# Will this change to a Trainium2 kernel pass its check?

The kernel runs 3 model parts in a row (pythia410, gru, glmedge) on the 8 cores of one Trainium2 chip. It is written with Tile and Bass and kept as a source tree under src/, which a build step joins into one file. The check builds it, runs it in the instruction-level simulator with the race detector on, and compares the outputs with a reference. The source before the change passes.

## The change

~~~diff
--- a/src/tuning.py
+++ b/src/tuning.py
@@ -1,10 +1,10 @@
 SLACK = 0.08
-BASE = (-1.0, 10.0, 20.0, 30.0, 40.0, 49.0, 60.0, 70.0, 83.0, 87.0)
-NORMALIZE, QKV, HIDDEN, ATTEND, PARTS, OWN, FINISH = -16.0, 5.0, 18.0, 2.0, 20.0, 15.0, 24.0
+BASE = (-31.0, 13.3, 23.1, 29.0, 44.0, 41.0, 66.0, 81.0, 101.0, 85.0)
+NORMALIZE, QKV, HIDDEN, ATTEND, PARTS, OWN, FINISH = 15.0, 10.0, 31.0, -27.0, 19.0, 15.0, 22.0
 CAUTION, HASTE = 2.0, 0.2
-STEP = -8.0
-UNITS = (29.0, -4.0, 85.0, 12.1)
-GLM = 60.0
-PIECES = 3.0
-TOKENS = 0.0
+STEP = 5.0
+UNITS = (36.5, -0.5, 79.0, 96.1)
+GLM = 38.6
+PIECES = 17.0
+TOKENS = -52.0
 
~~~

## Review

The change alters constants in src/tuning.py alone: BASE, the phase offsets except OWN, STEP, UNITS, GLM, PIECES and TOKENS. Which lines of src/ read these names, and in what role, such as priority, size or count?

~~~text
$ grep -rnE '\b(SLACK|BASE|NORMALIZE|QKV|HIDDEN|ATTEND|PARTS|OWN|FINISH|CAUTION|HASTE|STEP|UNITS|GLM|PIECES|TOKENS|tuning)\b' src
src/gru/config.py:7:UNITS = STEPS // PAIR
src/gru/config.py:8:OWN = 16
src/gru/tail.py:7:from src.tuning import CAUTION, HASTE
src/gru/tail.py:9:    return HASTE if u == c.UNITS - 1 else CAUTION
src/gru/tail.py:13:    rows = kit.outs[0][kit.own(2 * u * P, 2 * c.OWN), :].rearrange("(i two) f -> i two f", two=2)[:, 1, :]
src/gru/cell.py:5:from src.tuning import HASTE
src/gru/cell.py:68:    yield from kit.exchange.slices(("g_state", i), new[:], after=piece.end, caution=HASTE)
src/gru/loads.py:31:    pieces = v("b_mdown").rearrange("(c f) -> c f", f=P)[:, None, :].to_broadcast([8, c.OWN, P])
src/schedule.py:15:from src import tuning as t
src/schedule.py:20:        rank = t.BASE[b]
src/schedule.py:21:        kit.spawn(project.normalize(kit, st, b), rank + t.NORMALIZE)
src/schedule.py:22:        kit.spawn(project.qkv(kit, st, b), rank + t.QKV)
src/schedule.py:23:        kit.spawn(hidden.hidden(kit, st, b), rank + t.HIDDEN)
src/schedule.py:24:        kit.spawn(attend.attend(kit, st, b, rank + t.ATTEND), rank + t.ATTEND)
src/schedule.py:25:        kit.spawn(output.parts(kit, st, b), rank + t.PARTS)
src/schedule.py:26:        kit.spawn(output.own_rows(kit, st, b), rank + t.OWN)
src/schedule.py:27:        kit.spawn(output.finish(kit, st, b), t.STEP if b < g.STEPS else rank + t.FINISH)
src/schedule.py:41:        kit.spawn(cell.drive(kit, st, i), t.STEP)
src/schedule.py:42:        kit.spawn(cell.step(kit, st, i), t.STEP)
src/schedule.py:43:    for u in range(g.UNITS):
src/schedule.py:44:        rank = t.UNITS[u]
src/schedule.py:49:    st = e_loads.start(kit, t.GLM - t.PIECES)
src/schedule.py:51:    kit.spawn(query.blank(kit, st), t.GLM)
src/schedule.py:53:        kit.spawn(e_attend.flip_keys(kit, st, n), t.GLM)
src/schedule.py:62:        yield from e_output.parts(kit, st, mix_t, x, t.GLM)
src/schedule.py:64:    kit.spawn(front(), t.GLM)
src/schedule.py:78:        keys += [(n, u) for u in range(g.UNITS) for n in ("g_mixed", "g_rows")] + [("g_scatter", u) for u in range(g.UNITS - 1)]
src/common/weave.py:2:from src.tuning import SLACK
src/common/weave.py:82:            _, start, i, engine, us = min((self.tasks[i].rank, s, i, e, us) for s, e, us, i in starts if s <= first + SLACK)
src/common/exchange.py:5:from src.tuning import CAUTION
src/common/exchange.py:36:    def scatter(self, key, src, after=None, until=(), caution=CAUTION):
src/common/exchange.py:38:    def parts(self, key, src, after=None, until=(), caution=CAUTION):
src/common/exchange.py:40:    def gather(self, key, src, after=None, until=(), caution=CAUTION):
src/common/exchange.py:43:    def slices(self, key, src, after=None, until=(), caution=CAUTION):
src/common/exchange.py:45:    def split(self, key, src, after=None, until=(), caution=CAUTION):
src/memory.py:36:    for u in range(g.UNITS):
src/pythia410/config.py:1:TOKENS = 1280
src/pythia410/config.py:9:OWN = 16
src/pythia410/output.py:8:from src.tuning import CAUTION, HASTE
src/pythia410/output.py:11:    return HASTE if b in (0, 6, 7) else CAUTION
(55 lines in all)
~~~

Apart from TOKENS, the changed constants appear in src/schedule.py as ranks or terms of ranks, and src/common/weave.py picks the task of lowest rank within SLACK. How does src/schedule.py spawn the tasks, and which other orders does it set?

~~~text
$ cat -n src/schedule.py | sed -n '1,80p'
1	from src import memory
2	from src.common.kit import Kit
3	from src.common.types import BF16, F32, P
4	from src.common.weave import Do
5	from src.glmedge import attend as e_attend
6	from src.glmedge import config as e
7	from src.glmedge import loads as e_loads
8	from src.glmedge import output as e_output
9	from src.glmedge import query
10	from src.gru import cell, tail
11	from src.gru import config as g
12	from src.gru import loads as g_loads
13	from src.pythia410 import attend, hidden, loads, output, project
14	from src.pythia410 import config as p
15	from src import tuning as t
16	REPORT = True
17	def pythia410(kit):
18	    st = loads.start(kit, 0)
19	    for b in range(p.BLOCKS):
20	        rank = t.BASE[b]
21	        kit.spawn(project.normalize(kit, st, b), rank + t.NORMALIZE)
22	        kit.spawn(project.qkv(kit, st, b), rank + t.QKV)
23	        kit.spawn(hidden.hidden(kit, st, b), rank + t.HIDDEN)
24	        kit.spawn(attend.attend(kit, st, b, rank + t.ATTEND), rank + t.ATTEND)
25	        kit.spawn(output.parts(kit, st, b), rank + t.PARTS)
26	        kit.spawn(output.own_rows(kit, st, b), rank + t.OWN)
27	        kit.spawn(output.finish(kit, st, b), t.STEP if b < g.STEPS else rank + t.FINISH)
28	def warm_up(kit):
29	    piece = yield Do({"PE": 4.0}, until=("c_ones",), take=("bank",))
30	    acc = kit.bank(piece.slots[0], [P, P], F32)
31	    for i in range(60):
32	        kit.nc.tensor.matmul(acc[:], lhsT=kit.consts.ones[:], rhs=kit.consts.ones[:], start=True, stop=True)
33	    yield Do({"ACT": 0.3})
34	    junk = kit.new("p_mix", [P, P], BF16)
35	    kit.nc.scalar.copy(junk[:], acc[:])
36	    kit.give(*piece.slots)
37	def gru(kit):
38	    st = g_loads.start(kit, 1.0)
39	    st.states = kit.states
40	    for i in range(g.STEPS):
41	        kit.spawn(cell.drive(kit, st, i), t.STEP)
42	        kit.spawn(cell.step(kit, st, i), t.STEP)
43	    for u in range(g.UNITS):
44	        rank = t.UNITS[u]
45	        kit.spawn(tail.residual(kit, st, u), rank)
46	        kit.spawn(tail.mixed(kit, st, u), rank)
47	        kit.spawn(tail.mlp(kit, st, u), rank)
48	def glmedge(kit):
49	    st = e_loads.start(kit, t.GLM - t.PIECES)
50	    st.kt = {}
51	    kit.spawn(query.blank(kit, st), t.GLM)
52	    for n in range(e.HALF // 4):
53	        kit.spawn(e_attend.flip_keys(kit, st, n), t.GLM)
54	    x = lambda: kit.exchange.slots["g_final", 0][0][0 : e.SEQS, :]
55	    def front():
56	        yield from query.normalize(kit, st, x, (("g_final", 0), "e_matrices", "e_pick"))
57	        yield from query.project(kit, st)
58	        heads = yield from query.turn(kit, st)
59	        yield from query.place(kit, st, heads)
60	        weight = yield from e_attend.weights(kit, st)
61	        mix_t = yield from e_attend.mix(kit, st, weight)
62	        yield from e_output.parts(kit, st, mix_t, x, t.GLM)
63	        yield from e_output.finish(kit, st)
64	    kit.spawn(front(), t.GLM)
65	def run(tc, ins, outs):
66	    kit = Kit(tc, ins, outs, memory.ROWS, memory.RINGS)
67	    kit.mean_of_pieces, sixteen = kit.new("c_mean", [P, P], F32), kit.new("c_sixteen", [P, 16], BF16)
68	    with kit.exchange.opened(memory.swapped(kit)), tc.manual_schedule():
69	        kit.spawn(kit.consts.stage(), -20.0)
70	        kit.spawn(kit.consts.row_sum("c_wholes", sixteen), 14)
71	        kit.spawn(kit.consts.piece_mean(kit.mean_of_pieces, sixteen), 15)
72	        kit.spawn(kit.find_core(), 0.15)
73	        kit.spawn(warm_up(kit), 0.0)
74	        pythia410(kit)
75	        gru(kit)
76	        glmedge(kit)
77	        keys = [("p_scatter", b) for b in range(p.BLOCKS - 1)] + [("g_state", i) for i in range(g.STEPS)]
78	        keys += [(n, u) for u in range(g.UNITS) for n in ("g_mixed", "g_rows")] + [("g_scatter", u) for u in range(g.UNITS - 1)]
79	        kit.spawn(kit.exchange.settle((*keys, ("p_out", p.BLOCKS - 2)), keys), 99)
80	        end = kit.weave.run()
~~~

The grep shows src/memory.py reading UNITS of the GRU at line 36. Where are the tiles placed, and which tiles share bytes with which others over time?

~~~text
$ cat -n src/memory.py | sed -n '1,42p'
1	from src.common.types import BF16, F32, P
2	from src.glmedge import config as e
3	from src.glmedge import plan as e_plan
4	from src.gru import config as g
5	from src.gru import plan as g_plan
6	from src.pythia410 import config as p
7	from src.pythia410 import plan as p_plan
8	COMMON = {
9	    "c_minus_half": (4, 1),
10	    "f_gain": (32, 3),
11	    "c_ones": (256, 1),
12	    "c_zeros": (256, 1),
13	    "c_identity": (256, 1),
14	    "c_first": (256, 1),
15	    "c_middle": (256, 1),
16	    "c_mask": (256, 1),
17	    "c_mask_t": (256, 1),
18	    "c_total": (512, 2),
19	    "c_wholes": (64, 1),
20	    "c_sixteen": (32, 1),
21	    "c_flipped": (256, 1),
22	    "c_mean": (512, 1),
23	}
24	SCATTERS = p_plan.ROWS["p_scatter"][1]
25	ROWS = {**COMMON, **p_plan.ROWS, **g_plan.ROWS, **e_plan.ROWS}
26	RINGS = {**p_plan.RINGS, **g_plan.RINGS, **e_plan.RINGS}
27	def swapped(kit):
28	    wide = lambda name, slot: kit.new(name, [P, p.WIDTH], BF16, slot)[:]
29	    pieces = lambda name, slot: kit.new(name, [P, 8, P], BF16, slot)[:]
30	    parts = [pieces("p_scatter", i) for i in range(SCATTERS)]
31	    rows = [(("p_scatter", b), parts[b % SCATTERS]) for b in range(p.BLOCKS)]
32	    rows += [(("p_gather", b), wide("p_gather", b)) for b in range(p.BLOCKS)]
33	    states = [kit.new("g_state", [P, g.TILES, g.PAIR, g.ROWS], BF16, i) for i in range(2)]
34	    rows += [(("g_state", i), states[i // 2 % 2][:, :, i % 2, :]) for i in range(g.STEPS)]
35	    twice = {"g_rows": [wide("g_rows", i) for i in range(2)], "g_scatter": [pieces("g_scatter", i) for i in range(2)]}
36	    for u in range(g.UNITS):
37	        rows.append((("g_mixed", u), kit.new("g_mixed", [P, P], F32, u)[:]))
38	        rows += [((n, u), tiles[u % 2]) for n, tiles in twice.items()]
39	        rows.append((("g_final", u), wide("g_final", u)))
40	    swap = kit.new("e_swap", [P, 8, e.SHARE], BF16)
41	    kit.states = states
42	    return rows + [("e_split", swap[0 : e.HALF, :, :]), ("e_final", swap[64 : 64 + e.SEQS, :, :])]
~~~

The grep shows that line 82 of src/common/weave.py chooses by rank. What do weave.py lines 79 to 98 do when no task can start?

~~~text
$ cat -n src/common/weave.py | sed -n '75,98p'
75	    def run(self):
76	        while self.tasks:
77	            starts = [(*self._start(task), i) for i, task in enumerate(self.tasks)]
78	            first = min(starts)[0]
79	            if first >= LATE:
80	                waits = [(t.rank, t.do.costs, [k for k in t.do.until if k not in self.posted], t.do.take) for t in self.tasks]
81	                raise RuntimeError(f"nothing can go on: {waits}")
82	            _, start, i, engine, us = min((self.tasks[i].rank, s, i, e, us) for s, e, us, i in starts if s <= first + SLACK)
83	            task, taken = self.tasks[i], []
84	            for ring in task.do.take:
85	                slot = min(self.rings[ring], key=lambda s: (s.time, s.index))
86	                self.rings[ring].remove(slot)
87	                taken.append(slot)
88	            self.now = self.free[engine] = Moment(start + us, engine)
89	            self.log.append((engine, start, self.now, task.rank, task.stage.__name__))
90	            own, other = self.now, None
91	            if task.do.behind:
92	                begins = [(max(self.free.get(e, START), start + late), us, e) for e, (late, us) in task.do.behind.items()]
93	                begin, us, other = min(begins, key=lambda x: x[0] + x[1])
94	                self.now = self.free[other] = Moment(begin + us, other)
95	                self.log.append((other, begin, self.now, task.rank, task.stage.__name__))
96	            task.last = self.now
97	            self._advance(task, Piece(engine, own, taken, other))
98	        return self.now
~~~

src/memory.py places p_scatter by block modulo SCATTERS. Which rows of src/pythia410/plan.py overlay each other, and which rings guard them?

~~~text
$ cat -n src/pythia410/plan.py | sed -n '1,42p'
1	ROWS = {
2	    "p_qkv": (6144, 1),
3	    "p_up": (8192, 1),
4	    "p_out": (2048, 1),
5	    "p_down": (8192, 1),
6	    "p_gains": (16, 4),
7	    "p_bias_qkv": (768, 1),
8	    "p_bias_up": (1024, 1),
9	    "p_bias_sum": (512, 1),
10	    "p_turn": (320, 2),
11	    "p_x": (2048, 2),
12	    "p_hat": (2048, 1),
13	    "p_hat_t": (2048, 2),
14	    "p_ln_stats": (48, 2),
15	    "p_ln_mean": (8, 4),
16	    "p_ln_spread": (4, 4),
17	    "p_ln_scale": (4, 4),
18	    "p_heads": (512, 3),
19	    "p_part": (256, 4),
20	    "p_k": (5120, 1),
21	    "p_q": (512, 3),
22	    "p_v": (2600, 1),
23	    "p_max": (24, 4),
24	    "p_negmax": (4, 4),
25	    "p_exp": (5120, 2),
26	    "p_qkv_raw": (6144, 1, "p_down", 0),
27	    "p_turn_raw": (2048, 2, "p_exp", 0),
28	    "p_recip": (8, 4),
29	    "p_mix": (256, 2),
30	    "p_mix_t": (256, 3),
31	    "p_gelu": (2048, 2),
32	    "p_hid": (1024, 2),
33	    "p_send": (2048, 2),
34	    "p_raw": (1024, 2, "p_send", 0),
35	    "p_bias_part": (256, 2, "p_send", 1),
36	    "p_own_x": (256, 2),
37	    "p_own_xb": (512, 2),
38	    "p_own": (256, 3),
39	    "p_scatter": (2048, 3),
40	    "p_gather": (2048, 10),
41	}
42	RINGS = {name: ROWS[name][1] for name in ("p_x", "p_hat", "p_hat_t", "p_exp", "p_q", "p_mix_t", "p_gelu", "p_hid", "p_send", "p_own_x", "p_own_xb", "p_own")}
~~~

The schedule spawns the Pythia loads with rank 0 and uses ten blocks. What do the loads of src/pythia410/loads.py wait on, and where does TOKENS of the tuning file act?

~~~text
$ cat -n src/pythia410/loads.py | sed -n '1,80p'
1	from types import SimpleNamespace
2	from src.common import costs, fold
3	from src.common.types import ALU, BF16, F32, P
4	from src.common.weave import Do
5	from src.pythia410 import config as c
6	from src.pythia410 import plan
7	from src.tuning import BASE, TOKENS
8	def start(kit, rank):
9	    ins, stream = kit.ins, kit.stream
10	    st = SimpleNamespace(x={}, hat_t={}, hid={}, mix_t={}, q={}, xb={})
11	    w = lambda n: ins["pythia410_" + n][:, :]
12	    v = lambda n: ins["pythia410_" + n][:]
13	    tokens(kit, st, 0, rank)
14	    raw_qkv, load = stream.wide("p_qkv_raw", [w("w_q"), w("w_k"), w("w_v")], c.TILES, P)
15	    stream.add(rank, "w_qk", *load[0:2])
16	    stream.add(rank, "w_v", load[2], queue="ACT")
17	    small, loads = {}, []
18	    for name in ("g_a", "b_a", "g_m", "b_m"):
19	        small[name], load = stream.column("p_gains", v(name), c.TILES)
20	        loads += load
21	    b_qkv, load = stream.row("p_raw", [v("b_q"), v("b_k"), v("b_v")], P)
22	    loads += load
23	    b_up, load = stream.row("p_raw", [v("b_up")], c.HIDDEN_TILES * P)
24	    stream.add(rank, "p_small", *loads, *load)
25	    raw_up, load = stream.wide("p_up_raw", [w("w_up")], c.TILES, c.HIDDEN_TILES * P)
26	    tokens(kit, st, 1, rank + 0.05)
27	    stream.add(rank + 0.1, "w_up", *load, queue="ACT")
28	    turn_tables(kit, st, rank + 0.2)
29	    st.qkv = kit.new("p_qkv", [P, 3, c.TILES, P], BF16)
30	    st.up = kit.new("p_up", [P, c.TILES, c.HIDDEN_TILES * P], BF16)
31	    st.bias_qkv, st.bias_up = (kit.new(n, [P, s], BF16) for n, s in (("p_bias_qkv", 3 * P), ("p_bias_up", c.HIDDEN_TILES * P)))
32	    raw, scaled = (lambda t: lambda j: t[:, :, j, :])(raw_qkv), lambda j: st.qkv[:, :, j, :]
33	    kit.spawn(fold.scale(kit, "qkv", scaled, raw, small["g_a"], ("w_qk", "w_v", "p_small")), rank)
34	    kit.spawn(fold.bias(kit, "qkv", st.bias_qkv, raw, small["b_a"], b_qkv[:], ("w_qk", "w_v", "p_small")), rank)
35	    raw, scaled = lambda j: raw_up[:, 0, j, :], lambda j: st.up[:, j, :]
36	    kit.spawn(fold.scale(kit, "up", scaled, raw, small["g_m"], ("w_up", "p_small")), rank + 1.5)
37	    kit.spawn(fold.bias(kit, "up", st.bias_up, raw, small["b_m"], b_up[:], ("w_up", "p_small")), rank + 3)
38	    folded = ("qkv", ("qkv", "bias"))
39	    st.out = kit.new("p_out", [P, 1, c.WIDTH], BF16)
40	    st.down = kit.new("p_down", [P, c.HIDDEN_TILES, c.WIDTH], BF16)
41	    rows = w("w_down").rearrange("(j p) n -> p j n", p=P)
42	    both = [lambda: (st.out, st.out[:, 0, :], w("w_o")), lambda: (st.down, st.down[:], rows)]
43	    stream.add(rank + 0.4, "w_down", *both, until=folded, queue="ACT", piece=2048)
44	    tokens(kit, st, 2, rank + 0.3)
45	    row_biases(kit, st, rank + 0.5)
46	    for b in range(3, c.BLOCKS):
47	        tokens(kit, st, b, BASE[b] - TOKENS)
48	    buffers(kit, st)
49	    return st
50	def tokens(kit, st, b, rank):
51	    def load(slot):
52	        st.x[b] = kit.new("p_x", [P, c.WIDTH], BF16, slot), slot
53	        return st.x[b][0], st.x[b][0][:], kit.ins["pythia410_x"][b * P : (b + 1) * P, :]
54	    kit.stream.add(rank, ("x", b), load, queue="ACT", ring="p_x", late=costs.MARGIN if b > 2 else 0.0)
55	def turn_tables(kit, st, rank):
56	    nc, raw = kit.nc, [kit.new("p_turn_raw", [c.BLOCKS, P, c.TURN], BF16) for _ in range(2)]
57	    names = ("pythia410_cos", "pythia410_sin")
58	    loads = [lambda t=t, n=n: (t, t[:], kit.ins[n][:, :].rearrange("(b p) n -> b p n", p=P)) for t, n in zip(raw, names)]
59	    kit.stream.add(rank, "p_turn_raw", *loads)
60	    st.turn = [kit.new("p_turn", [P, c.BLOCKS, 2, c.TURN], BF16) for _ in range(2)]
61	    def flip():
62	        piece = yield Do({"PE": costs.pe(10, 16)}, until=("p_turn_raw", "c_identity"), take=("bank",))
63	        ps = kit.bank(piece.slots[0], [P, 2, c.TURN, 16], BF16)
64	        for t in range(2):
65	            for i in range(c.TURN):
66	                nc.tensor.transpose(ps[:, t, i, 0 : c.BLOCKS], raw[t][:, :, i], kit.consts.identity[0 : c.BLOCKS, 0 : c.BLOCKS])
67	        yield Do({"DVE": 4 * costs.dve(80)})
68	        for t, signs in enumerate(((1.0, 1.0), (-1.0, 1.0))):
69	            for half, sign in enumerate(signs):
70	                src = ps[:, t, :, 0 : c.BLOCKS].rearrange("p i b -> p b i")
71	                nc.vector.tensor_scalar(st.turn[t][:, :, half, :], src, sign, None, ALU.mult)
72	        kit.give(*piece.slots)
73	        kit.post("turn")
74	    kit.spawn(flip(), rank)
75	def row_biases(kit, st, rank):
76	    parts, loads = [kit.new("p_bias_part", [P, P], BF16) for _ in range(2)], []
77	    for part, name in zip(parts, ("b_o", "b_down")):
78	        src = kit.ins["pythia410_" + name][:].rearrange("(c f) -> c f", f=P)[:, None, :].to_broadcast([8, c.OWN, P])
79	        loads.append(lambda part=part, src=src: (part, part[:], src))
80	    kit.stream.add(rank, "p_bias_parts", *loads)
~~~

The schedule runs output.parts, own_rows and finish per block, with finish on STEP for the early blocks. Which tiles and sends does src/pythia410/output.py touch, and under which keys?

~~~text
$ cat -n src/pythia410/output.py | sed -n '1,43p'
1	from src.common import costs
2	from src.common.project import rows_out
3	from src.common.types import ALU, BF16, F32, P
4	from src.common.sums import add_parts
5	from src.common.weave import Do, Moment
6	from src.pythia410 import config as c
7	from src.pythia410 import plan
8	from src.tuning import CAUTION, HASTE
9	BUFFERS = plan.ROWS["p_scatter"][1]
10	def caution(b):
11	    return HASTE if b in (0, 6, 7) else CAUTION
12	def parts(kit, st, b):
13	    def terms():
14	        mix_t, hid = st.mix_t[b][0], st.hid[b][0]
15	        return [(mix_t[:], st.out[:, 0, :], [mix_t, st.out])] + [(hid[:, i, :], st.down[:, i, :], [hid, st.down]) for i in range(c.HIDDEN_TILES)]
16	    send, slot = yield from rows_out(kit, "p_send", terms, 5, (("mix", b), ("hid", b), "w_down"))
17	    kit.give(st.mix_t.pop(b)[1], st.hid.pop(b)[1])
18	    kit.post(("parts", b))
19	    if b >= BUFFERS:
20	        yield from kit.exchange.observe(("p_gather", b - BUFFERS))
21	    yield from kit.exchange.parts(("p_scatter", b), send[:], until=(("parts", b),), caution=caution(b))
22	    kit.give(slot)
23	    kit.post(("p_sent", b))
24	def own_rows(kit, st, b):
25	    piece = yield Do({"SP": costs.ISSUE}, until=("pid",), take=("p_own_x",))
26	    x = kit.new("p_own_x", [P, P], BF16, piece.slots[0])
27	    kit.stream.load([(x, x[:], kit.ins["pythia410_x"][kit.own(b * P, c.OWN), :].rearrange("i (c f) -> c i f", f=P))])
28	    last = yield Do({"POOL": costs.pool(P)}, after=Moment(piece.end + costs.LATENCY), until=("p_bias_sum",), take=("p_own_xb",))
29	    out = kit.new("p_own_xb", [P, P], F32, last.slots[0])
30	    kit.nc.gpsimd.tensor_tensor(out[:], x[:], st.bias_sum[:], ALU.add)
31	    kit.give(*piece.slots)
32	    st.xb[b] = out, last.slots[0]
33	    kit.post(("xb", b))
34	def finish(kit, st, b):
35	    key = ("p_gather", b)
36	    own, slot = yield from add_parts(kit, ("p_scatter", b), 0.5, lambda: st.xb[b][0][:], "p_own", (("xb", b),))
37	    kit.give(st.xb.pop(b)[1])
38	    yield from kit.exchange.gather(key, own[:], caution=caution(b))
39	    kit.give(slot)
40	    yield Do({"SP": costs.ISSUE}, until=(key,))
41	    kit.stream.store(kit.outs[0][b * P : (b + 1) * P, :], kit.exchange.slots[key][0])
42	    kit.post(("p_out", b))
43	    kit.post(("stored", b), costs.LATENCY)
~~~

weave.py raises only when nothing can start. New BASE puts block 5 (41.0) before 4 (44.0) and 9 (85.0) before 8 (101.0). Hazards: unwritten keys, rings held in another order, p_scatter slots overwritten. What does src/pythia410/attend.py wait for?

~~~text
$ cat -n src/pythia410/attend.py | sed -n '1,80p'
1	from src.common import costs
2	from src.common.types import ACT, ALU, AXIS, BF16, F32, P
3	from src.common.weave import Countdown, Do
4	from src.pythia410 import config as c
5	def maxima(kit, st, b, rank):
6	    nc, keys, consts, end = kit.nc, (b + 1) * P, kit.consts, None
7	    chunks = [(at, min(512, keys - at)) for at in range(0, keys, 512)]
8	    top = kit.new("p_max", [P, c.HEADS, 3], F32)
9	    left = Countdown(kit, ("max", b), c.HEADS * len(chunks))
10	    def reduce(ps, slots, h, i, after):
11	        yield Do({"DVE": costs.dve(ps.shape[1])}, after=after)
12	        nc.vector.tensor_reduce(top[:, h, i : i + 1], ps[:], AXIS.X, ALU.max)
13	        kit.give(*slots)
14	        left.one_done()
15	    for h in range(c.HEADS):
16	        for i, (at, n) in enumerate(chunks):
17	            last = at + n == keys
18	            piece = yield Do({"PE": costs.pe(n) + last * costs.pe(P)}, until=(("qk", b), "c_masks"), take=("bank",), after=end)
19	            ps, q = kit.bank(piece.slots[0], [P, n], F32), st.q[b][0]
20	            def scores():
21	                one = nc.tensor.matmul(ps[:], lhsT=q[:, h, :], rhs=st.k[:, h, at : at + n], start=True, stop=not last)
22	                if last:
23	                    one = nc.tensor.matmul(ps[:, n - P :], lhsT=consts.identity[:], rhs=consts.mask[:], start=False, stop=True)
24	                return one
25	            kit.sections.fill(scores, [q, st.k, ps] + [consts.identity, consts.mask] * last)
26	            kit.spawn(reduce(ps, piece.slots, h, i, piece.end), rank)
27	            end = piece.end
28	    yield Do({"DVE": 0.16}, until=(("max", b),))
29	    low = kit.new("p_negmax", [P, c.HEADS], BF16)
30	    nc.vector.tensor_reduce(low[:], top[:, :, 0 : len(chunks)], AXIS.X, ALU.max, negate=True)
31	    return low
32	def shift(kit, st, b, low):
33	    nc, row = kit.nc, slice(c.HEAD, c.HEAD + 1)
34	    piece = yield Do({"PE": costs.pe(P, 2)}, take=("bank",))
35	    ps = kit.bank(piece.slots[0], [P, c.HEADS, P], F32)
36	    for h in range(c.HEADS):
37	        nc.tensor.matmul(ps[row, h, :], lhsT=low[:, h : h + 1], rhs=kit.consts.identity[:], start=True, stop=True)
38	    last = yield Do(costs.evac(256))
39	    kit.copy(last.engine, st.q[b][0][row, :, :], ps[row, :, :])
40	    kit.give(*piece.slots)
41	def weights(kit, st, b, rank):
42	    nc, consts, (q, q_slot) = kit.nc, kit.consts, st.q[b]
43	    cells = [(j, h) for h in range(c.HEADS) for j in range(b + 1)]
44	    groups = [cells[at : at + 4] for at in range(0, len(cells), 4)]
45	    left, exp, held, end = Countdown(kit, ("exp", b), len(groups)), None, None, None
46	    def power(ps, slots, at, after):
47	        yield Do({"ACT": costs.act(ps.shape[1] * P)}, after=after)
48	        nc.scalar.activation(exp[:, at : at + ps.shape[1], :], ps[:], ACT.Exp, scale=c.SCALE)
49	        kit.give(*slots)
50	        left.one_done()
51	    for g, group in enumerate(groups):
52	        masked = any(j == b for j, _ in group)
53	        piece = yield Do({"PE": costs.pe(P, len(group) + masked)}, take=("bank",) if g else ("bank", "p_exp"), after=end)
54	        if g == 0:
55	            held = piece.slots[1]
56	            exp = kit.new("p_exp", [P, len(cells), P], BF16, held)
57	        ps = kit.bank(piece.slots[0], [P, len(group), P], F32)
58	        def scores():
59	            for i, (j, h) in enumerate(group):
60	                key = st.k[:, h, j * P : (j + 1) * P]
61	                one = nc.tensor.matmul(ps[:, i, :], lhsT=key, rhs=q[:, h, :], start=True, stop=j < b)
62	                if j == b:
63	                    one = nc.tensor.matmul(ps[:, i, :], lhsT=consts.identity[:], rhs=consts.mask_t[:], start=False, stop=True)
64	            return one
65	        kit.sections.fill(scores, [q, st.k, ps] + [consts.identity, consts.mask_t] * masked)
66	        kit.spawn(power(ps, piece.slots[:1], 4 * g, piece.end), rank)
67	        end = piece.end
68	    kit.give(q_slot)
69	    return {cell: exp[:, i, :] for i, cell in enumerate(cells)}, held
70	def attend(kit, st, b, rank):
71	    low = yield from maxima(kit, st, b, rank)
72	    yield from shift(kit, st, b, low)
73	    weight, held = yield from weights(kit, st, b, rank)
74	    yield from mix(kit, st, b, weight)
75	    kit.give(held)
76	def mix(kit, st, b, weight):
77	    nc = kit.nc
78	    piece = yield Do({"PE": costs.pe(c.HEAD, c.HEADS * (b + 1))}, until=(("exp", b),), take=("bank",))
79	    acc = kit.bank(piece.slots[0], [P, c.HEADS, c.HEAD + 1], F32)
80	    for h in range(c.HEADS):
~~~

Token loads for blocks 3 to 9 now rank at BASE plus 52 instead of BASE, so block 5 is loaded before 4 and 9 before 8. Which rings do normalize and qkv in src/pythia410/project.py take and return, and which keys do they post?

~~~text
$ cat -n src/pythia410/project.py | sed -n '1,56p'
1	from src.common import costs, flip, norm
2	from src.common.types import ALU, BF16, F32, P
3	from src.common.weave import Do, Shared
4	from src.pythia410 import config as c
5	def normalize(kit, st, b):
6	    x = lambda: st.x[b][0][:]
7	    mean, scale = yield from norm.statistics(kit, "p_ln", x, c.EPS, until=(("x", b),))
8	    piece = yield Do({"DVE": costs.dve16(c.WIDTH, 4)}, take=("p_hat",))
9	    hat = kit.new("p_hat", [P, c.WIDTH], BF16, piece.slots[0])
10	    norm.apply(kit, hat[:], x(), mean, scale)
11	    kit.give(st.x.pop(b)[1])
12	    def out(slot):
13	        st.hat_t[b] = Shared(kit, kit.new("p_hat_t", [P, c.TILES, P], BF16, slot), slot, 2)
14	        return st.hat_t[b].tile[:]
15	    yield from flip.rows(kit, out, lambda: hat[:], P, take=("p_hat_t",))
16	    kit.give(piece.slots[0])
17	    kit.post(("hat_t", b))
18	    kit.post(("normal", b))
19	def qkv(kit, st, b):
20	    nc, n = kit.nc, c.TURN
21	    piece = yield Do({"PE": costs.pe(3 * P, 9)}, until=(("hat_t", b), "qkv", ("qkv", "bias")), take=("bank",))
22	    hat_t = st.hat_t[b].tile
23	    acc = kit.bank(piece.slots[0], [P, 3, P], F32)
24	    for j in range(c.TILES):
25	        nc.tensor.matmul(acc[:], lhsT=hat_t[:, j, :], rhs=st.qkv[:, :, j, :], start=j == 0, stop=False)
26	    nc.tensor.matmul(acc[:], lhsT=kit.consts.first[:], rhs=st.bias_qkv[:], start=False, stop=True)
27	    st.hat_t[b].done()
28	    heads = acc[:, 0:2, :].rearrange("p a (h e) -> p (a h) e", h=c.HEADS)
29	    yield Do({"DVE": 4 * 0.16}, until=("turn",))
30	    out = kit.new("p_heads", [P, 4, c.HEAD], BF16)
31	    straight, crossed = (kit.new("p_part", [P, 4, 2 * n], F32) for _ in range(2))
32	    cos, sin = (t[:, b, :, :] for t in st.turn)
33	    both = lambda half: sin[:, None, half, :].to_broadcast([P, 4, n])
34	    flat = cos.rearrange("p a n -> p (a n)")[:, None, :].to_broadcast([P, 4, 2 * n])
35	    nc.vector.tensor_tensor(straight[:], heads[:, :, 0 : 2 * n], flat, ALU.mult)
36	    nc.vector.tensor_tensor(crossed[:, :, 0:n], heads[:, :, n : 2 * n], both(0), ALU.mult)
37	    nc.vector.tensor_tensor(crossed[:, :, n : 2 * n], heads[:, :, 0:n], both(1), ALU.mult)
38	    nc.vector.tensor_tensor(out[:, :, 0 : 2 * n], straight[:], crossed[:], ALU.add)
39	    yield Do({"ACT": costs.act(192) + costs.act(128)}, after=piece.end, until=("p_buffers",))
40	    nc.scalar.copy(out[:, :, 2 * n :], heads[:, :, 2 * n :])
41	    nc.scalar.copy(st.v[:, b, :, 0 : c.HEAD], acc[:, 2, :].rearrange("p (h e) -> p h e", h=c.HEADS))
42	    kit.give(*piece.slots)
43	    piece = yield Do({"PE": costs.pe(P, 4)}, take=("bank",))
44	    ps = kit.bank(piece.slots[0], [c.HEAD, 4, P], BF16)
45	    for s in range(4):
46	        nc.tensor.transpose(ps[:, s, :], out[:, s, :], kit.consts.identity[:])
47	    last = yield Do(costs.evac(256, 16), take=("p_q",))
48	    q, slot = st.queries[last.slots[0].index], last.slots[0]
49	    st.q[b] = q, slot
50	    kit.copy(last.engine, q[0 : c.HEAD, :, :], ps[:, 0:2, :])
51	    yield Do({"DVE": 0.12})
52	    nc.vector.memset(q[c.HEAD : c.HEAD + 1, :, :], 0.0)
53	    last = yield Do(costs.evac(256, 16), after=piece.end)
54	    kit.copy(last.engine, st.k[0 : c.HEAD, :, b * P : (b + 1) * P], ps[:, 2:4, :])
55	    kit.give(*piece.slots)
56	    kit.post(("qk", b))
~~~

At line 18 attend.py waits for ("qk", b) of its own block and for c_masks, yet lines 21 and 60 read st.k for blocks 0 to b; no line there waits for block 4 before attend(5). Do lines 80 to 102 of loads.py write st.k and st.v in full beforehand?

~~~text
$ cat -n src/pythia410/loads.py | sed -n '80,102p'
80	    kit.stream.add(rank, "p_bias_parts", *loads)
81	    st.bias_sum = kit.new("p_bias_sum", [P, P], F32)
82	    def add():
83	        yield Do({"POOL": costs.pool(P)}, until=("p_bias_parts",))
84	        kit.nc.gpsimd.tensor_tensor(st.bias_sum[:], parts[0][:], parts[1][:], ALU.add)
85	        kit.post("p_bias_sum")
86	    kit.spawn(add(), rank)
87	def buffers(kit, st):
88	    nc = kit.nc
89	    st.k = kit.new("p_k", [P, c.HEADS, c.TOKENS], BF16)
90	    st.queries = [kit.new("p_q", [P, c.HEADS, P], BF16, i) for i in range(plan.RINGS["p_q"])]
91	    st.v = kit.new("p_v", [P, c.BLOCKS, c.HEADS, c.HEAD + 1], BF16)
92	    def fill():
93	        yield Do({"POOL": 0.7})
94	        for q in st.queries:
95	            nc.gpsimd.memset(q[c.HEAD :, :, :], 0.0)
96	        nc.gpsimd.memset(st.v[:, :, :, c.HEAD : c.HEAD + 1], 0.5)
97	        yield Do({"ACT": costs.act(c.HEADS * c.TOKENS)}, until=("c_middle",))
98	        low, shape = slice(c.HEAD, P), [P - c.HEAD, c.HEADS * c.BLOCKS, P]
99	        cells = st.k[low, :, :].rearrange("p h (b t) -> p (h b) t", t=P)
100	        nc.scalar.copy(cells, kit.consts.middle[low, None, :].to_broadcast(shape))
101	        kit.post("p_buffers")
102	    kit.spawn(fill(), 0)
~~~

The waits on key and query are now in doubt across blocks. Which lines in the whole of src/ name the keys "qk", "normal", "hat_t" or "x", so that any order between blocks set elsewhere is found?

~~~text
$ grep -rnE '"(qk|normal|hat_t|x|exp|max)"|st\.k\b|st\.v\b' src
src/schedule.py:83:            for name, n in (("x", 10), ("hat_t", 10), ("parts", 10), ("p_out", 10), ("drive", 8), ("g_state", 8), ("g_total", 4), ("e_kt", 6)):
src/pythia410/project.py:7:    mean, scale = yield from norm.statistics(kit, "p_ln", x, c.EPS, until=(("x", b),))
src/pythia410/project.py:17:    kit.post(("hat_t", b))
src/pythia410/project.py:18:    kit.post(("normal", b))
src/pythia410/project.py:21:    piece = yield Do({"PE": costs.pe(3 * P, 9)}, until=(("hat_t", b), "qkv", ("qkv", "bias")), take=("bank",))
src/pythia410/project.py:41:    nc.scalar.copy(st.v[:, b, :, 0 : c.HEAD], acc[:, 2, :].rearrange("p (h e) -> p h e", h=c.HEADS))
src/pythia410/project.py:54:    kit.copy(last.engine, st.k[0 : c.HEAD, :, b * P : (b + 1) * P], ps[:, 2:4, :])
src/pythia410/project.py:56:    kit.post(("qk", b))
src/pythia410/loads.py:54:    kit.stream.add(rank, ("x", b), load, queue="ACT", ring="p_x", late=costs.MARGIN if b > 2 else 0.0)
src/pythia410/loads.py:89:    st.k = kit.new("p_k", [P, c.HEADS, c.TOKENS], BF16)
src/pythia410/loads.py:91:    st.v = kit.new("p_v", [P, c.BLOCKS, c.HEADS, c.HEAD + 1], BF16)
src/pythia410/loads.py:96:        nc.gpsimd.memset(st.v[:, :, :, c.HEAD : c.HEAD + 1], 0.5)
src/pythia410/loads.py:99:        cells = st.k[low, :, :].rearrange("p h (b t) -> p (h b) t", t=P)
src/pythia410/attend.py:9:    left = Countdown(kit, ("max", b), c.HEADS * len(chunks))
src/pythia410/attend.py:18:            piece = yield Do({"PE": costs.pe(n) + last * costs.pe(P)}, until=(("qk", b), "c_masks"), take=("bank",), after=end)
src/pythia410/attend.py:21:                one = nc.tensor.matmul(ps[:], lhsT=q[:, h, :], rhs=st.k[:, h, at : at + n], start=True, stop=not last)
src/pythia410/attend.py:25:            kit.sections.fill(scores, [q, st.k, ps] + [consts.identity, consts.mask] * last)
src/pythia410/attend.py:28:    yield Do({"DVE": 0.16}, until=(("max", b),))
src/pythia410/attend.py:45:    left, exp, held, end = Countdown(kit, ("exp", b), len(groups)), None, None, None
src/pythia410/attend.py:60:                key = st.k[:, h, j * P : (j + 1) * P]
src/pythia410/attend.py:65:        kit.sections.fill(scores, [q, st.k, ps] + [consts.identity, consts.mask_t] * masked)
src/pythia410/attend.py:78:    piece = yield Do({"PE": costs.pe(c.HEAD, c.HEADS * (b + 1))}, until=(("exp", b),), take=("bank",))
src/pythia410/attend.py:82:            nc.tensor.matmul(acc[:, h, :], lhsT=weight[j, h], rhs=st.v[:, j, h, :], start=j == 0, stop=j == b)
src/pythia410/hidden.py:7:    piece = yield Do({"PE": costs.pe(P, 9 * n)}, until=(("hat_t", b), "up", ("up", "bias")), take=("bank",))
~~~

The key grep printed no line that makes ("qk", 5) or attend(5) wait on block 4. Lines 96 to 100 of loads.py fill st.v's last column and st.k from partition HEAD up, not st.k below HEAD, so block 4's keys are unwritten until project.py line 54. Which lines in lib/concourse check reads of unwritten memory?

~~~text
$ grep -rnE '(uninit|unwritten|never.written|not.been.written|poison|require_finite|check_nan|nan_fill|fill_nan)' lib/concourse
(library or docs, not printed)
~~~

The library grep pointed to timeline_sim.py line 176, a flag check_uninitialized_reads set to True; its order against a NaN check was not shown. Does attention of block 5 or 9 read keys not yet written?

## Verdict

1. src/tuning.py alone changes, so spawn ranks move. BASE[5]=41.0 falls below BASE[4]=44.0, and BASE[9]=85.0 below BASE[8]=101.0; the old BASE rose throughout.
2. weave.py line 82 starts the lowest rank among ready pieces. loads.py line 47 therefore ranks tokens 5 at 93 before 4 at 96, and 9 at 137 before 8 at 153. normalize and qkv follow the same order. p_hat has one slot, returned after the flip (project.py line 16), so normalize(4) trails normalize(5).
3. attend.py line 18 waits for ("qk", b) and c_masks, yet lines 21 and 60 read st.k of blocks 0 to b, and line 82 reads st.v likewise. The old BASE rose from block to block. Now attend(5) at rank 14 likely starts before qkv(4) at 54 writes keys (line 54); attend(9) at 58 likewise precedes qkv(8) at 111.
4. loads.py lines 96 to 100 fill st.k from partition HEAD up only, so the lower rows are unwritten.
5. p_scatter reuse is closed by output.py line 20.
6. Open: ring deadlock over p_own_xb was not simulated; NaN might be reported first. The unwritten keys weigh most: bad read.

Forecast: bad read.

## The check

~~~text
tile_stack_pythia410_gru_glmedge.py: 41 modules, 1758 lines
E   concourse.bass_interp.WorkerFailure: Worker process crashed during simulation: 1 (exit code 1), 2 (exit code 1), 3 (exit code 1), 4 (exit code 1), 5 (exit code 1), 6 (exit code 1), 7 (exit code 1), 8 (exit code 1)
E   Worker 1 raised RuntimeError: Attempt to read data for sbuf tensor p_k_164 (id: 65) accessed memory that's partially uninitialized [len(self.mem_ids) = 531]
E   caused by RuntimeError: in instruction I-1479: OpDebugInfo(OpDebugInfoData { op_name: None, tensorizer_id: None, filename: Some("tile_stack_pythia410_gru_glmedge.py"), lineno: Some(1358), bass_funcname: Some("pythia410_attend__maxima.<locals>.scores"), kernel_name: Some("test_tile_stack_pythia410_gru_glmedge:timed_kernel"), 
E   (The other workers' errors are in this exception's `raised`, and on stderr.)
1 failed
~~~

## Finding the cause

The run raised a read of partly uninitialized p_k in scores of maxima, at line 1358 of the joined file, by the printed error of worker 1; all eight workers crashed. In which order did the weave log and the reports put x, hat_t and parts of blocks 4, 5, 8 and 9?

~~~text
$ grep -rnE '^(x|hat_t|parts|p_out|drive|g_state|g_total|e_kt) |^weave:' check.log
(not printed)
~~~

The same output names instruction I-1479 but no block in the printed lines. At which times did the weave start the pieces of qkv, and at which ranks, so that block 5 (51.0) and block 4 (54.0) can be told apart?

~~~text
$ grep -rnE '^LOG .* (51.0|54.0|95.0|111.0) qkv' check.log
(nothing)
~~~

attend(5) runs at rank 14.0 and attend(4) at 17.0, attend(9) at 58.0 and attend(8) at 74.0. When did their pieces start in the weave log?

~~~text
$ grep -rnE '^LOG PE .* (14.0|58.0) attend' check.log
(nothing)
~~~

The report gave hat_t at 47.2 for block 5 and 57.7 for block 4, and 97.4 for block 9 against 117.2 for block 8; the patterns for LOG lines matched nothing. Which log lines carry the names attend or qkv at ranks 14, 51 and 54?

~~~text
$ grep -rnE 'LOG.*(14\.0|51\.0|54\.0) +(attend|qkv|pythia)' check.log
(43 lines in all)
~~~

The order of hat_t is inverted for 4 and 5 and for 8 and 9. Where exactly do the lines of attend.py that wait on ("qk", b) and the line that issues the mix stand?

~~~text
$ grep -rnE until= src/pythia410/attend.py
18:            piece = yield Do({"PE": costs.pe(n) + last * costs.pe(P)}, until=(("qk", b), "c_masks"), take=("bank",), after=end)
28:    yield Do({"DVE": 0.16}, until=(("max", b),))
78:    piece = yield Do({"PE": costs.pe(c.HEAD, c.HEADS * (b + 1))}, until=(("exp", b),), take=("bank",))
~~~

Do attend.py lines 81 to 96 hold or return rings, such as p_mix_t, that attention of block 5 could keep from block 4 once it waits for block 4's keys?

~~~text
$ cat -n src/pythia410/attend.py | sed -n '76,96p'
76	def mix(kit, st, b, weight):
77	    nc = kit.nc
78	    piece = yield Do({"PE": costs.pe(c.HEAD, c.HEADS * (b + 1))}, until=(("exp", b),), take=("bank",))
79	    acc = kit.bank(piece.slots[0], [P, c.HEADS, c.HEAD + 1], F32)
80	    for h in range(c.HEADS):
81	        for j in range(b + 1):
82	            nc.tensor.matmul(acc[:, h, :], lhsT=weight[j, h], rhs=st.v[:, j, h, :], start=j == 0, stop=j == b)
83	    yield Do({"DVE": 0.14 + costs.dve(P)})
84	    recip = kit.new("p_recip", [P, c.HEADS], F32)
85	    nc.vector.reciprocal(recip[:], acc[:, :, c.HEAD])
86	    rows = kit.new("p_mix", [P, c.HEADS, c.HEAD], BF16)
87	    nc.vector.tensor_tensor(rows[:], acc[:, :, 0 : c.HEAD], recip[:, :, None].to_broadcast([P, c.HEADS, c.HEAD]), ALU.mult)
88	    kit.give(*piece.slots)
89	    piece = yield Do({"PE": costs.pe(P)}, take=("bank", "p_mix_t"))
90	    ps = kit.bank(piece.slots[0], [P, P], BF16)
91	    nc.tensor.transpose(ps[:], rows[:].rearrange("p h e -> p (h e)"), kit.consts.identity[:])
92	    last = yield Do(costs.evac(P, 16))
93	    st.mix_t[b] = kit.new("p_mix_t", [P, P], BF16, piece.slots[1]), piece.slots[1]
94	    kit.copy(last.engine, st.mix_t[b][0][:], ps[:])
95	    kit.give(piece.slots[0])
96	    kit.post(("mix", b))
~~~

The log puts block 5's maxima on PE from 59.22, while block 4's qkv starts on PE at 63.32. attend.py lines 76 to 96 take p_mix_t only after the scores. Does making maxima wait for every block's keys up to its own cure the read?

The message names p_k, read partly uninitialized by scores in maxima. In attend.py, line 18 waits for ("qk", b) of its own block, while line 21 reads the st.k columns of blocks 0 to b. Before the change BASE rose from block to block. The change set BASE[4]=44.0 above BASE[5]=41.0, and BASE[8]=101.0 above BASE[9]=85.0. x of block 5 was posted at 36.6 and hat_t at 47.2, against 43.0 and 57.7 for block 4. The log puts block 5's maxima on PE from 59.22 to 60.21, before block 4's qkv starts on PE at 63.32, so columns 512 to 639 below HEAD were still unwritten. Blocks 9 and 8 are exposed likewise, with hat_t at 97.4 and 117.2.

~~~diff
--- a/src/pythia410/attend.py
+++ b/src/pythia410/attend.py
@@ -15,7 +15,7 @@
     for h in range(c.HEADS):
         for i, (at, n) in enumerate(chunks):
             last = at + n == keys
-            piece = yield Do({"PE": costs.pe(n) + last * costs.pe(P)}, until=(("qk", b), "c_masks"), take=("bank",), after=end)
+            piece = yield Do({"PE": costs.pe(n) + last * costs.pe(P)}, until=(*(("qk", j) for j in range(b + 1)), "c_masks"), take=("bank",), after=end)
             ps, q = kit.bank(piece.slots[0], [P, n], F32), st.q[b][0]
             def scores():
                 one = nc.tensor.matmul(ps[:], lhsT=q[:, h, :], rhs=st.k[:, h, at : at + n], start=True, stop=not last)
~~~

Attention of blocks 5 and 9 waits until the keys and values of blocks 4 and 8 are written, so no uninitialized p_k should be read and the new ranks stay in force. The check likely passes; the remaining risk is a ring held by the waiting block.

~~~text
tile_stack_pythia410_gru_glmedge.py: 41 modules, 1758 lines
Relative error of output 0 in the simulator: 3.591e-03
Relative error of output 1 in the simulator: 4.843e-03
Relative error of output 2 in the simulator: 6.028e-03
1 passed
~~~

## Why

In src/pythia410/attend.py, maxima waited for ("qk", b) of its own block, while its scores read the p_k columns of blocks 0 to b. The change to src/tuning.py put BASE[5]=41.0 below BASE[4]=44.0 and BASE[9]=85.0 below BASE[8]=101.0. The weave log, as quoted above, has block 5's maxima on PE from 59.22, before block 4's qkv at 63.32. The run stopped on a partly uninitialized p_k in scores. Its printed message names no block, and the runs do not separate the two pairs. With the wait widened to every block up to b and the new constants kept, the check passed.

In these runs, waiting for a block's own keys alone held with the rising BASE and failed with the new constants, while waiting for all keys up to that block held with the new constants.

Read before the verdict: src/schedule.py:1-80, src/memory.py:1-42, src/common/weave.py:75-98, src/pythia410/plan.py:1-42, src/pythia410/loads.py:1-80, src/pythia410/output.py:1-43, src/pythia410/attend.py:1-80, src/pythia410/project.py:1-56, src/pythia410/loads.py:80-102.
